# Will this change to a Trainium2 kernel pass its check?

The kernel runs 3 model parts in a row (dino, conformer, roberta) on the 8 cores of one Trainium2 chip. It is written with Tile and Bass and kept as a source tree under src/, which a build step joins into one file. The check builds it, runs it in the instruction-level simulator with the race detector on, and compares the outputs with a reference. The source before the change passes.

## The change

~~~diff
--- a/src/common/stream.py
+++ b/src/common/stream.py
@@ -7,7 +7,7 @@
         self.nbytes = 2
         for n in self.shape[1:]:
             self.nbytes *= n
-RATE = 0.8
+RATE = 0.6
 SEMS = 10
 PIECE = 1024
 class Weights:
--- a/src/common/vectors.py
+++ b/src/common/vectors.py
@@ -1,12 +1,13 @@
 from src.common.env import BF16, F32
 class Pack:
-    def __init__(self, env, name, items, rows_at, cols_at, bank, queue=None):
+    def __init__(self, env, name, items, rows_at, cols_at, bank, queues=()):
         self.env, self.name, self.cols_at, self.bank = env, name, cols_at, bank
         self.first, self.used = {}, 0
         self.rows = env.arena.sb(name + "_rows", [128, 128], BF16, rows_at)
-        for key, vec in items:
+        for i, (key, vec) in enumerate(items):
+            queue = queues[i % len(queues)] if queues else env.nc.sync
             n = vec.shape[-1] // 128
-            (queue or env.nc.sync).dma_start(out=self.rows[self.used : self.used + n, :], in_=vec.rearrange("(c p) -> c p", p=128))
+            queue.dma_start(out=self.rows[self.used : self.used + n, :], in_=vec.rearrange("(c p) -> c p", p=128))
             self.first[key] = self.used
             self.used += n
         assert self.used <= 128, self.used
--- a/src/dino/layer.py
+++ b/src/dino/layer.py
@@ -45,10 +45,11 @@
         go(first, 2)
         share = Share(env, [self.k[:], self.v[:]], 4)
         env.consts.settle()
+        go(first, 1)
         self.cols = self.vectors.pack.flip()
         self.cols.scale("b_q", c.HALF_CHUNKS, c.SCALE)
         keys = project.keys(self, h, 0)
-        for stage, count in ((first, 1), (second, 1), (first, 1), (second, 1), (keys, 1), (second, 1), (third, 1), (second, 1), (third, 1), (keys, 2), (third, 2), (keys, 3)):
+        for stage, count in ((second, 1), (first, 1), (second, 1), (keys, 1), (second, 1), (third, 1), (second, 1), (third, 1), (keys, 2), (third, 2), (keys, 3)):
             go(stage, count)
         main, extra = c.key_views(self.k)
         flat = lambda ap: ap.rearrange("p c n -> p (c n)")
--- a/src/dino/plan.py
+++ b/src/dino/plan.py
@@ -44,7 +44,7 @@
     def __init__(self, env, plan):
         ins = {k[5:]: v for k, v in env.ins.items() if k.startswith("dino_")}
         names = ("g_a", "b_a", "b_q", "b_k", "b_v", "g_m", "b_m", "b_gate", "b_up")
-        self.pack = Pack(env, "d_cols", [(n, ins[n][:]) for n in names], plan.pack_rows, plan.cols, FLIP[1], env.nc.scalar)
+        self.pack = Pack(env, "d_cols", [(n, ins[n][:]) for n in names], plan.pack_rows, plan.cols, FLIP[1], (env.nc.scalar, env.nc.gpsimd))
     def later(self, env, plan):
         ins = {k[5:]: v for k, v in env.ins.items() if k.startswith("dino_")}
         self.scale = {n: broadcast(env, "d_" + n, ins[n][:], at) for n, at in plan.scale.items()}
~~~

## Review

The change alters RATE, the queues of the Pack loads, and the place of one first stage before flip. How does src/common/stream.py issue weight loads, and how do credit, semaphores and slots gate them?

~~~text
$ cat -n src/common/stream.py | sed -n '1,80p'
1	from concourse import mybir
2	from src.common.arena import Ring
3	from src.common.env import BF16
4	class Load:
5	    def __init__(self, key, source, shape):
6	        self.key, self.source, self.shape = key, source, list(shape)
7	        self.nbytes = 2
8	        for n in self.shape[1:]:
9	            self.nbytes *= n
10	RATE = 0.8
11	SEMS = 10
12	PIECE = 1024
13	class Weights:
14	    def __init__(self, tiles, per):
15	        self.tiles, self.per = tiles, per
16	    def __getitem__(self, key):
17	        rows, chunk, cols = key
18	        return self.tiles[chunk // self.per][rows, chunk % self.per, cols]
19	    def whole(self):
20	        return [t[:] for t in self.tiles]
21	class Stream:
22	    def __init__(self, env, start, size):
23	        self.env, self.ring = env, Ring(start, size)
24	        self.loads, self.tiles, self.begun, self.pieces = [], {}, 0, []
25	        self.after, self.held, self.credit = None, 0, 0.0
26	        self.sems, self.issued = [env.tc.alloc_semaphore(f"weights{i}") for i in range(SEMS)], 0
27	    def add(self, loads):
28	        self.loads += loads
29	    def pump(self, count, after=None):
30	        for i in range(count):
31	            if not self.pieces and not self.open():
32	                return i
33	            tile, source = self.pieces.pop(0)
34	            sem = self.sems[self.issued % SEMS]
35	            self.issued += 1
36	            with self.env.tc.tile_critical(name="weights", done={(sem, 16): [tile[:]]}) as section:
37	                self.env.nc.sync.dma_start(out=tile[:], in_=source).then_inc(sem, 16)
38	            if after is not None:
39	                info = mybir.DependencyInfo(mybir.DependencyClass.Sync, mybir.DependencyReason.DATA)
40	                self.env.tc.add_manual_dep(section, after.name, info, reason="pace of the weight stream")
41	        return count
42	    def open(self):
43	        if self.begun == len(self.loads):
44	            return False
45	        load = self.loads[self.begun]
46	        at = self.ring.take(load.key, load.nbytes)
47	        if at is None:
48	            return False
49	        _, chunks, width = load.shape
50	        per = max(1, PIECE // width)
51	        for i in range(0, chunks, per):
52	            tile = self.env.arena.sb(f"w_{load.key}_{i}", [128, per, width], BF16, at + 2 * i * width)
53	            self.pieces.append((tile, load.source[:, i : i + per, :]))
54	        self.tiles[load.key] = Weights([tile for tile, _ in self.pieces], per)
55	        self.begun += 1
56	        return True
57	    def tick(self, units):
58	        free = max(0, units - self.held)
59	        self.held = max(0, self.held - units)
60	        self.credit = min(self.credit + RATE * free, 4.0)
61	        if self.after is not None and self.credit >= 1:
62	            self.credit -= self.pump(int(self.credit), self.after)
63	    def hold(self, units):
64	        self.held = max(self.held, units)
65	    def resume(self):
66	        self.held = 0
67	    def get(self, key):
68	        while key not in self.tiles or self.tiles[key] is self.last and self.pieces:
69	            begun, left = self.begun, len(self.pieces)
70	            self.pump(1)
71	            assert (begun, left) != (self.begun, len(self.pieces)), ("the ring is full ahead of", key)
72	        return self.tiles[key]
73	    @property
74	    def last(self):
75	        return self.tiles.get(self.loads[self.begun - 1].key)
76	    def done(self, *keys):
77	        for key in keys:
78	            self.ring.give(key)
79	            del self.tiles[key]
80	def row_blocks(key, w, rows, per):
~~~

The diff moves one first stage ahead of flip in src/dino/layer.py. In what order does the dino layer run its stages before and after flip?

~~~text
$ cat -n src/dino/layer.py | sed -n '1,80p'
1	from concourse import bass
2	from src.common.env import ACT, BF16, F32
3	from src.common.exchange import Share, Swap
4	from src.common.stream import names
5	from src.common.sums import Sum, alternate, chunks_of, release
6	from src.common.weave import chain, go, run, weave
7	from src.dino import config as c, plan as p, project
8	from src.dino.attention import Attention
9	from src.dino.ffn import up
10	from src.dino.plan import Plan, Vectors
11	from src.dino.settle import add_sum, norm, scale_weights, settle
12	class Layer:
13	    def __init__(self, env):
14	        self.env, self.plan = env, Plan()
15	        self.load_x()
16	        self.vectors = Vectors(env, self.plan)
17	    def tile(self, name, shape, at, dtype=BF16):
18	        return self.env.arena.sb("d_" + name, shape, dtype, at)
19	    def load_x(self):
20	        env = self.env
21	        self.q = self.tile("q", [128, c.HEADS, c.TOKENS], self.plan.q)
22	        env.nc.gpsimd.memset(self.q[:], 0.0)
23	        pair, x = env.rank // 2, env.ins["dino_x"]
24	        first = (pair * c.MAIN, pair * c.MAIN + 128, pair * c.EXTRA + 4 * c.MAIN)
25	        self.x_in = []
26	        for i, (_, rows) in enumerate(c.TILES):
27	            t = self.tile(f"xin{i}", [128, c.WIDTH], self.plan.x_in[i])
28	            env.nc.sync.dma_start(out=t[:rows, :], in_=x[bass.ds(first[i], rows), :])
29	            self.x_in.append(t)
30	        self.x = [self.tile(f"x{i}", [128, c.WIDTH], at, F32) for i, at in enumerate(self.plan.x)]
31	    def sums(self):
32	        plan = self.plan
33	        return [Sum(self.env, "d_sum", rows, c.WIDTH, p.SUMS[t], plan.send[t], plan.recv[t]) for t, (_, rows) in enumerate(c.TILES)]
34	    def rows(self, s, t, swap, acts, name, chunks, bias):
35	        first, rows = c.TILES[t]
36	        weights = chunks_of(self.env, "d_" + name, chunks, 3 if chunks == c.HALF_CHUNKS else 4)
37	        last = {"last": release(self.env, "d_" + name, 3 if chunks == c.HALF_CHUNKS else 4)} if t == 2 else {}
38	        return s.product(lambda kc: acts[:, kc, first : first + rows], weights, self.vectors.bias[bias], swap, alternate(self.env), each=t < 2, **last)
39	    def attend(self):
40	        env, plan = self.env, self.plan
41	        h = self.tile("h", [128, c.CHUNKS, c.TOKENS], plan.h)
42	        self.k = self.tile("k", [128, c.KEYS * c.HALF_CHUNKS], plan.k)
43	        self.v = self.tile("v", [128, c.KEY_CHUNKS, c.HALF], plan.v)
44	        first, second, third = (norm(self, self.x_in[t], t, h, "g_a", "b_a", p.FLIP) for t in range(3))
45	        go(first, 2)
46	        share = Share(env, [self.k[:], self.v[:]], 4)
47	        env.consts.settle()
48	        self.cols = self.vectors.pack.flip()
49	        self.cols.scale("b_q", c.HALF_CHUNKS, c.SCALE)
50	        keys = project.keys(self, h, 0)
51	        for stage, count in ((first, 1), (second, 1), (first, 1), (second, 1), (keys, 1), (second, 1), (third, 1), (second, 1), (third, 1), (keys, 2), (third, 2), (keys, 3)):
52	            go(stage, count)
53	        main, extra = c.key_views(self.k)
54	        flat = lambda ap: ap.rearrange("p c n -> p (c n)")
55	        keys_of = lambda t: lambda s: flat(main[:, 2 * s + t])
56	        values_of = lambda t: lambda s: self.v[:, 2 * s + t, :]
57	        k_slots = main.rearrange("p (s t) c n -> p s t c n", t=2)
58	        v_slots = self.v[:, :8, :].rearrange("p (s t) n -> p s t n", t=2)
59	        env.stream.hold(999)
60	        share.share([keys_of(0)], [k_slots[:, 1:, 0]])
61	        run(project.keys(self, h, 1))
62	        share.share([keys_of(1), lambda s: flat(extra[:, s])], [k_slots[:, 1:, 1], extra[:, 1:]])
63	        run(project.values(self, h, 0))
64	        share.share([values_of(0)], [v_slots[:, 1:, 0]])
65	        run(project.values(self, h, 1), project.values(self, h, 2))
66	        share.share([values_of(1), lambda s: self.v[s * c.EXTRA : (s + 1) * c.EXTRA, 8, :]], [v_slots[:, 1:, 1], self.v[c.EXTRA :, 8, :]])
67	        self.share = share
68	        env.stream.done(*names("d_w_k", 2), *names("d_w_v", 2))
69	        run(weave(chain(project.queries(self, h, 0), project.queries(self, h, 1)), self.copy_x(), (2, 5, 8)))
70	        env.stream.done(*names("d_w_q", 2))
71	        return self.tile("mix", [128, c.HALF_CHUNKS, c.TOKENS], plan.mix)
72	    def copy_x(self):
73	        for t, (_, rows) in enumerate(c.TILES):
74	            self.env.nc.scalar.copy(self.x[t][:rows, :], self.x_in[t][:rows, :])
75	            yield
76	    def project_out(self, mix):
77	        env, plan = self.env, self.plan
78	        attention = Attention(self, mix).steps()
79	        go(attention, 5)
80	        self.share.close()
~~~

Line 48 of the layer calls flip on the pack, whose class the diff changes in src/common/vectors.py. What do the transposes and the evacuation in flip read?

~~~text
$ cat -n src/common/vectors.py | sed -n '1,60p'
1	from src.common.env import BF16, F32
2	class Pack:
3	    def __init__(self, env, name, items, rows_at, cols_at, bank, queue=None):
4	        self.env, self.name, self.cols_at, self.bank = env, name, cols_at, bank
5	        self.first, self.used = {}, 0
6	        self.rows = env.arena.sb(name + "_rows", [128, 128], BF16, rows_at)
7	        for key, vec in items:
8	            n = vec.shape[-1] // 128
9	            (queue or env.nc.sync).dma_start(out=self.rows[self.used : self.used + n, :], in_=vec.rearrange("(c p) -> c p", p=128))
10	            self.first[key] = self.used
11	            self.used += n
12	        assert self.used <= 128, self.used
13	    def flip(self):
14	        env, r = self.env, self.used
15	        flipped = env.arena.ps(self.name + "_flip", [128, 128], BF16, self.bank)
16	        env.nc.tensor.transpose(flipped[:, :r], self.rows[:r, :], env.consts.ident[:r, :r])
17	        self.cols = env.arena.sb(self.name, [128, 128], F32, self.cols_at)
18	        env.nc.vector.tensor_copy(self.cols[:, :r], flipped[:, :r])
19	        return self
20	    def scale(self, key, chunks, factor):
21	        i = self.first[key]
22	        self.env.nc.vector.tensor_scalar_mul(self.cols[:, i : i + chunks], self.cols[:, i : i + chunks], factor)
23	    def col(self, key, chunk=0):
24	        i = self.first[key] + chunk
25	        return self.cols[:, i : i + 1]
26	    def over(self, key, chunks, n):
27	        i = self.first[key]
28	        return self.cols[:, i : i + chunks].unsqueeze(2).to_broadcast([128, chunks, n])
29	def broadcast(env, name, vec, at):
30	    tile = env.arena.sb(name, [128, vec.shape[-1]], BF16, at)
31	    env.nc.sync.dma_start(out=tile[:], in_=vec.partition_broadcast(128))
32	    return tile
33	def bias_row(env, name, vec, at):
34	    tile = env.arena.sb(name, [1, vec.shape[-1]], BF16, at)
35	    env.nc.sync.dma_start(out=tile[:], in_=vec.unsqueeze(0))
36	    return tile
~~~

The diff gives the dino pack bank as FLIP[1] in src/dino/plan.py. Which banks are FLIP, and where do the rows and columns of the pack lie?

~~~text
$ cat -n src/dino/plan.py | sed -n '1,70p'
1	from src.common import layout
2	from src.common.stream import Load, row_blocks
3	from src.common.vectors import Pack, bias_row, broadcast
4	from src.dino import config as c
5	SUMS = ((0, 1, 2), (3, 4, 5), (6,))
6	TURN = (0, 1, 2, 3, 4, 5)
7	SCORES = (0, 3)
8	PFLIP = (6, 7)
9	FLIP = (6, 7)
10	FLIP_SETTLE, TURN_SETTLE = ((0, 1), (3, 4), (6, 7)), (0, 1, 2)
11	class Plan:
12	    def __init__(self):
13	        main, keys, values = layout.MAIN.again(), layout.KEYS.again(), layout.VALUES.again()
14	        small, spare, row = layout.SMALL.again(), layout.SPARE.again(), 2 * c.WIDTH
15	        self.x = main.several(3, 2 * row)
16	        self.h = main.take(2 * c.CHUNKS * c.TOKENS)
17	        self.scale = {n: main.take(row) for n in ("ls_a", "ls_m")}
18	        self.bias = {n: main.take(row) for n in ("b_o", "b_down")}
19	        self.send, self.recv = main.several(3, row), main.several(3, row)
20	        self.x_in = self.recv
21	        self.k, self.v = keys.take(2 * c.HALF_CHUNKS * c.KEYS), values.take(2 * c.KEY_CHUNKS * c.HALF)
22	        self.q, self.mix = small.take(2 * c.HEADS * c.TOKENS), small.take(2 * c.HALF_CHUNKS * c.TOKENS)
23	        self.p, self.diag = small.several(3, 2 * c.KEYS), small.several(2, 256)
24	        self.flipped = spare.several(3, 2 * c.KEYS)
25	        self.pack_rows, self.cols = spare.take(256), spare.take(512)
26	        self.normed = [spare.take(row), self.flipped[0]]
27	        self.normed.append(self.normed[0])
28	        self.hidden = self.k
29	        values = values.again()
30	        self.y, self.gate = values.several(3, row), values.several(2, 4 * c.TOKENS)
31	def loads(ins):
32	    w = {k[5:]: v for k, v in ins.items() if k.startswith("dino_w_")}
33	    out = []
34	    for name in ("w_k", "w_v", "w_q"):
35	        out += row_blocks("d_" + name, w[name], c.WIDTH, 6)
36	    out += row_blocks("d_w_o", w["w_o"], c.HALF, 3)
37	    for i in range(c.BLOCKS):
38	        for name in ("w_gate", "w_up"):
39	            cols = slice(c.BLOCK * i, c.BLOCK * i + c.BLOCK)
40	            out.append(Load(f"d_{name}{i}", w[name][:, cols].rearrange("(c p) n -> p c n", p=128), (128, c.CHUNKS, c.BLOCK)))
41	    out += row_blocks("d_w_down", w["w_down"], c.HIDDEN, 4)
42	    return out
43	class Vectors:
44	    def __init__(self, env, plan):
45	        ins = {k[5:]: v for k, v in env.ins.items() if k.startswith("dino_")}
46	        names = ("g_a", "b_a", "b_q", "b_k", "b_v", "g_m", "b_m", "b_gate", "b_up")
47	        self.pack = Pack(env, "d_cols", [(n, ins[n][:]) for n in names], plan.pack_rows, plan.cols, FLIP[1], env.nc.scalar)
48	    def later(self, env, plan):
49	        ins = {k[5:]: v for k, v in env.ins.items() if k.startswith("dino_")}
50	        self.scale = {n: broadcast(env, "d_" + n, ins[n][:], at) for n, at in plan.scale.items()}
51	        self.bias = {n: bias_row(env, "d_" + n, ins[n][:], at) for n, at in plan.bias.items()}
~~~

The source showed that flip transposes pack rows into bank FLIP[1] and stores cols, and that pump orders by manual dependency when it is given after. Five hazards stand: cols read by the moved stage before it exists, PSUM banks 6 and 7 held by two live tiles, gpsimd queue order of pack loads, rate change moving DMA semaphores and ring slots, and a sem count reached by two loads. What does norm, which layer.py line 11 imports from src/dino/settle.py, do in each of its steps?

~~~text
$ cat -n src/dino/settle.py | sed -n '1,70p'
1	from src.common.env import ALU
2	from src.common.flip import flip, scaled
3	from src.common.norms import Moments, normalize
4	from src.common.sums import chunks_of
5	from src.dino import config as c
6	def scale_weights(layer, engine, name, key, count, per, bias):
7	    scale, row = layer.vectors.scale[name], layer.vectors.bias[bias]
8	    engine.tensor_tensor(out=row[:], in0=row[:], in1=scale[0:1, :], op=ALU.mult)
9	    for w in chunks_of(layer.env, key, count, per):
10	        engine.tensor_tensor(out=w, in0=w, in1=scale[:], op=ALU.mult)
11	        yield
12	def add_sum(layer, s, t, out, moments=None):
13	    nc, rows, x = layer.env.nc, c.TILES[t][1], layer.x[t]
14	    for n in range(3):
15	        s.join(n)
16	        nc.vector.tensor_add(out[:rows, s.cols(n)], x[:rows, s.cols(n)], s.acc[n])
17	        if moments:
18	            moments.take(out[:rows, s.cols(n)])
19	        if n < 2:
20	            yield
21	def norm(layer, x, t, h, gain, bias, banks, moments=None):
22	    env = layer.env
23	    first, rows = c.TILES[t]
24	    if moments is None:
25	        moments = Moments(env, rows, 3, c.EPS)
26	        for n in range(3):
27	            moments.take(x[:rows, 512 * n : 512 * n + 512])
28	    mean, rstd = moments.finish()
29	    yield
30	    xn = layer.tile("xn", [128, c.WIDTH], layer.plan.normed[t])
31	    cut = 896
32	    normalize(env, [(xn[:rows, :cut], x[:rows, :cut]), (xn[:rows, cut:], x[:rows, cut:])], mean, rstd, rows)
33	    yield
34	    def evac(j, psum, on_act):
35	        scaled(env, h[:, j, first : first + rows], psum, layer.cols.col(gain, j), layer.cols.col(bias, j), on_act)
36	    yield from flip(env, xn, rows, c.CHUNKS, banks, evac)
37	def settle(layer, s, t, h, gain, bias, banks):
38	    moments = Moments(layer.env, c.TILES[t][1], 3, c.EPS)
39	    yield from add_sum(layer, s, t, layer.x[t], moments)
40	    yield from norm(layer, layer.x[t], t, h, gain, bias, banks, moments)
~~~

Norm calls flip, which src/dino/settle.py line 2 imports from src/common/flip.py. At which yields does the generator allocate banks, transpose, and evacuate?

~~~text
$ cat -n src/common/flip.py | sed -n '1,40p'
1	from src.common.env import ACT, ALU, BF16
2	def flip(env, src, rows, chunks, banks, evac):
3	    cut = chunks - chunks * 3 // 8
4	    parts = [range(cut), range(cut, chunks)]
5	    pt = [env.arena.ps("flip", [128, len(part), 128], BF16, bank) for part, bank in zip(parts, banks)]
6	    for ps, part in zip(pt, parts):
7	        for i, c in enumerate(part):
8	            env.nc.tensor.transpose(ps[:, i, :rows], src[:rows, 128 * c : 128 * c + 128], env.consts.ident[:rows, :rows])
9	    yield
10	    for on_act, (ps, part) in enumerate(zip(pt, parts)):
11	        for i, c in enumerate(part):
12	            evac(c, ps[:, i, :rows], on_act)
13	    yield
14	def scaled(env, out, src, gain, bias, on_act):
15	    if on_act:
16	        env.nc.scalar.activation(out=out, in_=src, func=ACT.Identity, bias=bias, scale=gain)
17	    else:
18	        env.nc.vector.tensor_scalar(out=out, in0=src, scalar1=gain, scalar2=bias, op0=ALU.mult, op1=ALU.add)
~~~

Norm holds its flip tiles in banks 6 and 7 from its third step to its fourth, and the fourth reads layer.cols, which the pack flip in bank 7 must first write. The order now puts the pack flip between the two. Whether a later tile in the same bank takes the slot or waits for it is not yet known. Which pages of docs describe the release of tiles, slots and deadlock?

~~~text
$ grep -rnE '[Dd]eadlock|[Rr]eleas|offset=' docs
(library or docs, not printed)
~~~

docs/trainium-docs/programming-models/02-tile.md lines 48 to 65 describe tiles with offsets. For a later tile on the bytes of an earlier one that still has readers ahead, does the first write wait for the release or take the bytes?

~~~text
$ cat -n docs/trainium-docs/programming-models/02-tile.md | sed -n '44,68p'
(library or docs, not printed)
~~~

The same page points at line 206 to slots freed later on one engine, and at line 246 to releases per tile. Does a later reader of the earlier tile extend its release, and must engine order follow the written order?

~~~text
$ cat -n docs/trainium-docs/programming-models/02-tile.md | sed -n '196,275p'
(library or docs, not printed)
~~~

The layer and the pack both import from src/common/env.py. Does the environment set a manual schedule, reuse_waits, or any option that changes how engine order and slots are treated?

~~~text
$ cat -n src/common/env.py | sed -n '1,50p'
1	from contextlib import ExitStack, contextmanager
2	from concourse import mybir
3	from src.common.arena import Arena
4	BF16, F32 = mybir.dt.bfloat16, mybir.dt.float32
5	ACT = mybir.ActivationFunctionType
6	ALU = mybir.AluOpType
7	AX = mybir.AxisListType
8	ENGINE = mybir.EngineType
9	ORDERED = {ENGINE.PE, ENGINE.Activation, ENGINE.DVE, ENGINE.Pool, ENGINE.SP}
10	class Env:
11	    def __init__(self, tc, ins, outs, arena, small):
12	        self.tc, self.nc, self.ins, self.outs = tc, tc.nc, ins, outs
13	        self.arena, self.small = arena, small
14	        self.rank = tc.nc.sync.partition_id()
15	        self.consts = None
16	        self.stream = None
17	    @classmethod
18	    @contextmanager
19	    def open(cls, tc, ins, outs):
20	        with ExitStack() as stack:
21	            arena = Arena(stack.enter_context(tc.sbuf_pool(name="arena", bufs=1)), stack.enter_context(tc.psum_pool(name="banks", bufs=1)))
22	            small = stack.enter_context(tc.sbuf_pool(name="small", bufs=4))
23	            stack.enter_context(tc.manual_schedule(engines=ORDERED))
24	            yield cls(tc, ins, outs, arena, small)
25	    def stat(self, name, cols, dtype=F32):
26	        return self.small.tile([128, cols], dtype, name=name)
~~~

The pages say that a tile's first write waits for the last use of tiles written earlier on its bytes, and env.py line 23 fixes the written order on five engines, so the banks hazard points to a cycle. The rate hazard is open: pump reuses ten semaphores in turn and lists each in done. Which lines of the Tile page say how increments of a done semaphore from several sections are counted and ordered?

~~~text
$ grep -rnE done= docs/trainium-docs/programming-models/02-tile.md
(library or docs, not printed)
~~~

The Tile page's grep pointed to lines 140 to 149. How are increments of a shared semaphore counted between sections?

~~~text
$ cat -n docs/trainium-docs/programming-models/02-tile.md | sed -n '136,162p'
(library or docs, not printed)
~~~

By line 157 of the page, a section's increment of a semaphore listed in done= is held back while the count of the section before it is still short, so two loads on one weight semaphore are not counted together. The hazard that weighs most is bank 7, with the cycle of the pack flip and norm's fourth step. How does the check on the changed kernel end?

## Verdict

1. The change lowers RATE to 0.6, spreads the pack loads over the scalar and gpsimd queues, and moves the third step of first ahead of pack.flip().
2. Before, layer.py lines 45 to 48 ran two steps of norm (statistics, normalize; settle.py lines 29 and 33), then the pack flip. Bank 7 was copied out to cols before norm placed its own tile there.
3. Now step three (flip.py lines 5 to 9) places flip tiles in banks 6 and 7 and transposes into them; the chunks from cut on lie in bank 7. Their readers, the evacuations at flip.py lines 10 to 12, belong to step four, written after pack.flip().
4. pack.flip() places d_cols_flip in FLIP[1], bank 7 (plan.py lines 9 and 47). By the Tile page, lines 48 and 246, its transpose waits for the last use of the earlier tile: the scalar activations of step four. These read layer.cols as gain and bias (settle.py line 35), written by vectors.py line 18 from d_cols_flip. The cycle closes: transpose, activation, cols, transpose. env.py line 23 keeps the written order on each engine, so the pack's transpose cannot go ahead of norm's.
5. Semaphores: by the Tile page, line 157, a section's increment of a semaphore listed in done= is held back while the count of the section before it is still short. Ring space at the lower rate and the gpsimd queue were not worked through; both stay open, and weigh less.
6. The cycle likely stops the build.

Forecast: deadlock.

## The check

~~~text
tile_stack_dino_conformer_roberta.py: 41 modules, 1731 lines
E   concourse.bass_interp.DeadlockException: Deadlock detected!
E   Tile d_cols_flip_356 (needed by I-357, InstMatmult from src/common/vectors.py:17) is waiting for a slot of tag 'offset=14336 bytes=2048 bufs=1 align_bytes=32' of pool 'banks' (bufs=1); all of that tag's slots are held by flip_343.
E   If the tiles on a line above must be live at the same time, raise bufs= for their tag or give some of them another tag.
E   If tiles on the same bytes must be live at the same time, give one of them other bytes, for example with offset= or a larger ring window.
Core 0 deadlocked waiting for tile slot d_cols_flip_356 (space=PSUM, bytes=262144, tag=Some("offset=14336 bytes=2048 bufs=1 align_bytes=32_banks_98")) in I-357
(cores stuck: [0]; every core's waits and its program are in check.log)
1 failed
~~~

## Finding the cause

The check failed at d_cols_flip, which waits for the slot at offset 14336, that is bank 7 at 2048 bytes a bank, held by flip. One cure that keeps the early stage is another bank for the pack. Which banks does project.keys use first after the pack flip?

~~~text
$ cat -n src/dino/project.py | sed -n '1,60p'
1	from src.common.env import ACT, ALU, F32
2	from src.common.linear import accumulate
3	from src.dino import config as c, plan as p
4	def flipped(layer, h, span, key, bias, outs):
5	    env, nc = layer.env, layer.env.nc
6	    w = [env.stream.get(f"{key}{i}") for i in range(2)]
7	    first, n = c.SPANS[span]
8	    for m in range(c.HALF_CHUNKS):
9	        ps = env.arena.ps("d_proj", [128, n], F32, env.arena.next(p.TURN))
10	        accumulate(nc, ps[:], ((w[kc // 6][:, kc % 6, 128 * m : 128 * m + 128], h[:, kc, first : first + n]) for kc in range(c.CHUNKS)))
11	        for i, (view, at, size) in enumerate(outs):
12	            if (m + i) % 2:
13	                nc.scalar.activation(out=view[:, m, :], in_=ps[:, at - first : at - first + size], func=ACT.Identity, bias=layer.cols.col(bias, m))
14	            else:
15	                nc.vector.tensor_scalar_add(view[:, m, :], ps[:, at - first : at - first + size], layer.cols.col(bias, m))
16	        yield 2
17	def keys(layer, h, span):
18	    main, extra = c.key_views(layer.k)
19	    outs = [(main[:, 0], 0, 128)] if span == 0 else [(main[:, 1], 128, 128), (extra[:, 0], c.MAIN, c.EXTRA)]
20	    return flipped(layer, h, span, "d_w_k", "b_k", outs)
21	def queries(layer, h, span):
22	    env, nc = layer.env, layer.env.nc
23	    w = [env.stream.get(f"d_w_q{i}") for i in range(2)]
24	    first, n = c.SPANS[span]
25	    for m in range(c.HALF_CHUNKS):
26	        ps = env.arena.ps("d_proj", [128, n], F32, env.arena.next(p.TURN))
27	        accumulate(nc, ps[:], ((w[kc // 6][:, kc % 6, 128 * m : 128 * m + 128], h[:, kc, first : first + n]) for kc in range(c.CHUNKS)))
28	        low, high, bias = slice(0, 64), slice(64, 128), layer.cols.col("b_q", m)
29	        nc.vector.tensor_scalar(out=layer.q[low, 2 * m, first : first + n], in0=ps[low, :], scalar1=c.SCALE, scalar2=bias[low, :], op0=ALU.mult, op1=ALU.add)
30	        nc.vector.tensor_scalar(out=layer.q[high, 2 * m + 1, first : first + n], in0=ps[high, :], scalar1=c.SCALE, scalar2=bias[high, :], op0=ALU.mult, op1=ALU.add)
31	        yield 2
32	def values(layer, h, t):
33	    env, nc = layer.env, layer.env.nc
34	    w = [env.stream.get(f"d_w_v{i}") for i in range(2)]
35	    first, rows = c.TILES[t]
36	    for half in range(2):
37	        cols = slice(384 * half, 384 * half + 384)
38	        ps = env.arena.ps("d_val", [128, 384], F32, env.arena.next(p.TURN))
39	        accumulate(nc, ps[:rows, :], ((h[:, kc, first : first + rows], w[kc // 6][:, kc % 6, cols]) for kc in range(c.CHUNKS)))
40	        out = layer.v[:rows, t if t < 2 else 8, cols]
41	        if half:
42	            nc.scalar.copy(out, ps[:rows, :])
43	        else:
44	            nc.vector.tensor_copy(out, ps[:rows, :])
45	        yield 2
~~~

The pack flip is placed by the name FLIP[1] in src/dino/plan.py. Which lines of src/ place PSUM tiles through arena.ps?

~~~text
$ grep -rnE 'arena\.ps\(|psum\.tile' src
src/handover.py:39:        ps = env.arena.ps("c_back", [128, roberta.CHUNKS, 128], BF16, roberta_plan.SUMS[1][t])
src/dino/project.py:9:        ps = env.arena.ps("d_proj", [128, n], F32, env.arena.next(p.TURN))
src/dino/project.py:26:        ps = env.arena.ps("d_proj", [128, n], F32, env.arena.next(p.TURN))
src/dino/project.py:38:        ps = env.arena.ps("d_val", [128, 384], F32, env.arena.next(p.TURN))
src/dino/attention.py:37:        s = self.s[i] = env.arena.ps("d_s", [128, 1536], F32, env.arena.next(p.SCORES))
src/dino/attention.py:50:        parts = [(0, env.arena.ps("d_flip", [128, 3, 128], F32, p.PFLIP[0])[:]), (3, env.arena.ps("d_flip", [128, 4, 128], F32, p.PFLIP[1])[:]), (7, two)]
src/dino/ffn.py:10:            one = env.arena.ps("d_" + name, [128, n], F32, env.arena.next(banks))
src/common/sums.py:16:            self.bank = self.bank if n else env.arena.ps(self.name + "_acc", [128, 512], F32, self.banks[0])
src/common/sums.py:19:            acc = env.arena.ps(self.name + "_acc", [128, 512], F32, self.banks[n])[:r, :]
src/common/flip.py:5:    pt = [env.arena.ps("flip", [128, len(part), 128], BF16, bank) for part, bank in zip(parts, banks)]
src/common/arena.py:8:        return self.psum.tile(list(shape), dtype, name=name, offset=bank * BANK)
src/common/vectors.py:16:        flipped = env.arena.ps(self.name + "_flip", [128, 128], BF16, self.bank)
src/common/hidden.py:9:        ps = env.arena.ps("up", [128, 128], F32, env.arena.next(banks))
src/roberta/project.py:8:    ps = env.arena.ps("r_proj", [128, c.HALF_CHUNKS, 128], F32, env.arena.next(p.TURN) if bank is None else bank)
src/roberta/project.py:32:    ps = env.arena.ps("r_val", [128, c.HALF], F32, env.arena.next(p.TURN))
src/roberta/attention.py:28:        s = self.s[j] = env.arena.ps("r_s", [128, 2, c.TOKENS], F32, env.arena.next(p.SCORES))
src/roberta/attention.py:33:        ps = env.arena.ps("r_flip", [128, 4, 128], F32, env.arena.next(p.PFLIP))
src/roberta/attention.py:45:            self.av = self.env.arena.ps("r_av", [128, c.HALF_CHUNKS, 128], F32, p.MIX)
src/conformer/turn.py:25:            ps = env.arena.ps("c_turn", [128, 2, 128], BF16, p.FLIP)
src/conformer/turn.py:35:    ps = env.arena.ps("c_proj", shape, F32, env.arena.next(p.TURN))
src/conformer/turn.py:44:    other = env.arena.ps("c_other", shape, F32, env.arena.next(p.TURN))
src/conformer/layer.py:82:        ps = env.arena.ps("c_val", [128, c.HALF], F32, env.arena.next(p.TURN))
src/conformer/project.py:19:    ps = env.arena.ps("c_proj", [128, c.FRAMES], F32, env.arena.next_bank(BANKS))
src/conformer/project.py:38:            ps = env.arena.ps("c_turn", [128, 128], BF16, 7)
src/conformer/project.py:57:        ps = env.arena.ps("c_val", [128, c.HALF], F32, env.arena.next_bank(BANKS))
src/conformer/project.py:71:        other = env.arena.ps("c_other", [128, c.FRAMES], F32, env.arena.next_bank(BANKS))
src/conformer/conv.py:23:        one = env.arena.ps("c_gated", shape, F32, env.arena.next(p.TURN))
src/conformer/conv.py:67:            self.ps = env.arena.ps("c_conv", [128, c.CHANNELS], F32, p.TURN[t])
src/conformer/attention.py:30:        s = self.s[i] = env.arena.ps("c_s", [128, c.KEYS], F32, env.arena.next(p.SCORES))
src/conformer/attention.py:37:        ps = self.env.arena.ps("c_flip", [128, 4, 128], F32, p.PFLIP)
src/conformer/attention.py:44:            self.av = self.env.arena.ps("c_av", [128, c.HEADS, 128], F32, p.MIX)
~~~

The listing showed arena.ps calls, and project.keys draws its banks from p.TURN, 0 to 5, in accumulations written after the pack flip, while norm holds 6 and 7. Does the kernel pass once the pack's flip lies in the last bank of TURN, bank 5, with the early stage kept?

The message names d_cols_flip, needed by the transpose at vectors.py line 17, waiting for the slot at offset 14336 of pool banks, bank 7, held by flip. The added go(first, 1) in dino/layer.py runs the third step of norm before pack.flip(), so flip.py line 5 places its second tile in bank 7. That tile's last use is the evacuation of chunks 8 to 11 (flip.py lines 10 to 12), written later, which reads layer.cols (settle.py line 35). Those columns are copied at vectors.py line 18 (line 19 once changed) from d_cols_flip, placed in FLIP[1], also bank 7 (dino/plan.py line 47). The slot waits for the evacuation, and the evacuation waits for the slot. The earlier stage set it off; a bank apart from 6 and 7 breaks the cycle.

~~~diff
--- a/src/dino/plan.py
+++ b/src/dino/plan.py
@@ -44,7 +44,7 @@
     def __init__(self, env, plan):
         ins = {k[5:]: v for k, v in env.ins.items() if k.startswith("dino_")}
         names = ("g_a", "b_a", "b_q", "b_k", "b_v", "g_m", "b_m", "b_gate", "b_up")
-        self.pack = Pack(env, "d_cols", [(n, ins[n][:]) for n in names], plan.pack_rows, plan.cols, FLIP[1], (env.nc.scalar, env.nc.gpsimd))
+        self.pack = Pack(env, "d_cols", [(n, ins[n][:]) for n in names], plan.pack_rows, plan.cols, TURN[-1], (env.nc.scalar, env.nc.gpsimd))
     def later(self, env, plan):
         ins = {k[5:]: v for k, v in env.ins.items() if k.startswith("dino_")}
         self.scale = {n: broadcast(env, "d_" + n, ins[n][:], at) for n, at in plan.scale.items()}
~~~

The build should get past d_cols_flip, because bank 5 has no earlier tile whose last use comes after the pack flip. The kernel likely passes; the least certain parts are the lower rate of the weight stream and the pack loads on the gpsimd queue.

~~~text
tile_stack_dino_conformer_roberta.py: 41 modules, 1731 lines
Relative error of output 0 in the simulator: 3.386e-03
Relative error of output 1 in the simulator: 5.330e-03
Relative error of output 2 in the simulator: 5.830e-03
1 passed
~~~

## Why

In src/dino/layer.py the added go(first, 1) runs the third step of norm before pack.flip(), so src/common/flip.py line 5 places a tile flip in bank 7. Its readers, the scalar evacuations in the fourth step, come later and take gain and bias from layer.cols. Those columns are copied from d_cols_flip, which lies in bank 7 too. The build stopped with d_cols_flip waiting for the slot held by flip. With the early step, the RATE of 0.6 and the two queues kept, moving d_cols_flip to TURN[-1], bank 5, made the check pass, which isolates the shared bank. In these runs, the pack flip in bank 7 held when written before norm's transposes and failed when written between them and the evacuations; in that later place it held in bank 5.

Read before the verdict: src/common/stream.py:1-80, src/dino/layer.py:1-80, src/common/vectors.py:1-60, src/dino/plan.py:1-70, src/dino/settle.py:1-70, src/common/flip.py:1-40, docs/trainium-docs/programming-models/02-tile.md:44-68, docs/trainium-docs/programming-models/02-tile.md:196-275, src/common/env.py:1-50, docs/trainium-docs/programming-models/02-tile.md:136-162.
